# Will this change to a Trainium2 kernel pass its check?

The kernel runs 3 model parts in a row (fnetl, yuan, dsdec) on the 8 cores of one Trainium2 chip. It is written with Tile and Bass and kept as a source tree under src/, which a build step joins into one file. The check builds it, runs it in the instruction-level simulator with the race detector on, and compares the outputs with a reference. The source before the change passes.

## The change

~~~diff
--- a/src/common/banks.py
+++ b/src/common/banks.py
@@ -1,24 +1,15 @@
-from contextlib import contextmanager
 from src.common.base import F32, P
 BANK_BYTES = 2048
-SETS = {"all": tuple(range(8)), "chain": (0, 1, 2, 3, 4), "bulk": (5, 6, 7)}
+BANKS = 8
 class Banks:
     def __init__(self, pool):
-        self.pool, self.turn, self.now = pool, dict.fromkeys(SETS, 0), "all"
-    def use(self, name):
-        self.now = name
-    @contextmanager
-    def using(self, name):
-        before, self.now = self.now, name
-        yield
-        self.now = before
+        self.pool, self.turn = pool, 0
     def take(self, shape, dtype=F32):
         n = 4 if dtype == F32 else 2
         for s in shape[1:]:
             n *= s
         assert n <= BANK_BYTES and shape[0] <= P
-        banks = SETS[self.now]
-        bank = banks[self.turn[self.now] % len(banks)]
-        self.turn[self.now] += 1
+        bank = self.turn % BANKS
+        self.turn += 1
         return self.pool.tile(list(shape), dtype, name=f"bank{bank}", offset=BANK_BYTES * bank)
 
--- a/src/common/ordering.py
+++ b/src/common/ordering.py
@@ -1,10 +1,9 @@
 class Filler:
-    def __init__(self, pieces, banks):
-        self.pieces, self.banks = list(pieces), banks
+    def __init__(self, pieces):
+        self.pieces = list(pieces)
     def take(self, n):
-        with self.banks.using("bulk"):
-            for _ in range(min(n, len(self.pieces))):
-                self.pieces.pop(0)()
+        for _ in range(min(n, len(self.pieces))):
+            self.pieces.pop(0)()
     def rest(self):
         self.take(len(self.pieces))
 
--- a/src/schedule.py
+++ b/src/schedule.py
@@ -46,8 +46,7 @@
         with traffic(run, windows, ytraffic.NAMES + dtraffic.NAMES):
             qkv.run(tc, a, run.pool)
             run.s.advance("y_qkv")
-            a.banks.use("chain")
-            cached, bulk = Filler(cache.pieces(tc, a), a.banks), yflow.bulk_pieces(run)
+            cached, bulk = Filler(cache.pieces(tc, a)), yflow.bulk_pieces(run)
             yflow.last_tokens(run, cached)
             ftraffic.store(run)
             dflow.attention(run, cached, bulk)
--- a/src/yuan/flow.py
+++ b/src/yuan/flow.py
@@ -7,7 +7,7 @@
     for j in range(6):
         pieces += [lambda j=j: mlp.gate_b(a, pool, pipe, held, j), lambda j=j: mlp.up_b(a, pipe, held, j)]
     pieces += [lambda r=r, c=c: mlp.down_b(a, pipe, r, c) for c in range(2) for r in range(8)]
-    return Filler(pieces, a.banks)
+    return Filler(pieces)
 def last_tokens(run, cached):
     tc, nc, a, s, pool, ex = run.tc, run.nc, run.a, run.s, run.pool, run.ex
     bulk = attend.Bulk(nc, a, pool)
~~~

## Review

The diff removes the bank sets "chain" and "bulk" from Banks, so filler pieces and the main chain draw PSUM banks from one rotation. Where are banks taken, switched or wrapped in a Filler across src/?

~~~text
$ grep -rnE 'banks|Banks|Filler|\.take\(|\.rest\(|psum' src
src/schedule.py:7:from src.common.ordering import Filler
src/schedule.py:49:            a.banks.use("chain")
src/schedule.py:50:            cached, bulk = Filler(cache.pieces(tc, a), a.banks), yflow.bulk_pieces(run)
src/common/arena.py:44:    def __init__(self, plan, sbuf, banks):
src/common/arena.py:45:        self.plan, self.sbuf, self.banks, self.tiles = plan, sbuf, banks, {}
src/common/arena.py:62:        return self.banks.take(shape, dtype)
src/common/banks.py:5:class Banks:
src/common/banks.py:20:        banks = SETS[self.now]
src/common/banks.py:21:        bank = banks[self.turn[self.now] % len(banks)]
src/common/run.py:3:from src.common.banks import Banks
src/common/run.py:10:        psum = stack.enter_context(tc.tile_pool(name="banks", bufs=1, space=bass.MemoryType.PSUM))
src/common/run.py:13:        self.a = Arena(plan, sbuf, Banks(psum))
src/common/pipeline.py:22:                    g.take(self, g.out)
src/common/ordering.py:1:class Filler:
src/common/ordering.py:2:    def __init__(self, pieces, banks):
src/common/ordering.py:3:        self.pieces, self.banks = list(pieces), banks
src/common/ordering.py:5:        with self.banks.using("bulk"):
src/common/ordering.py:9:        self.take(len(self.pieces))
src/fnetl/mlp.py:7:    banks = [[a.bank((P, 4, ROWS)) for _ in range(2)] for _ in range(HT)]
src/fnetl/mlp.py:13:                chain(nc, banks[m][h][:], pairs, first=c == 0, last=c == CHUNKS - 1)
src/fnetl/mlp.py:17:            nc.scalar.activation(out, banks[m][h][:], ACT.Gelu_apprx_tanh, bias=column(a, "fnetl_b_m0up", m))
src/fnetl/dft.py:13:    banks = [a.bank((P, n, 2 * ROWS)) for n in (3, 3, 2)]
src/fnetl/dft.py:17:            steps.append((banks[k // 3][:, k % 3, :], a.at("f_x", t)[:, k::DT], a["f_turned"][:, t, :], t == 0 and k % 3 == 0))
src/fnetl/dft.py:19:    for i, bank in enumerate(banks):
src/dsdec/flow.py:16:    cached.rest()
src/dsdec/flow.py:23:    banks = []
src/dsdec/flow.py:25:        attend.scores(nc, a, banks, lo)
src/dsdec/flow.py:27:    attend.scores(nc, a, banks, 1024)
src/dsdec/flow.py:29:    normalized(nc, pool, banks, ROWS, SCALE)
src/dsdec/flow.py:30:    bulk.take(2)
src/dsdec/flow.py:35:    bulk.take(2)
src/dsdec/flow.py:39:    bulk.take(8)
src/dsdec/flow.py:45:    output.gate_up(tc, a, run.pool, lambda: (bulk.take(8), yout.bulk(run, 0)), lambda: bulk.take(2))
src/dsdec/flow.py:49:    bulk.rest()
src/dsdec/attend.py:20:def scores(nc, a, banks, lo):
src/dsdec/attend.py:24:    banks.append((a["d_p"][:, lo : lo + n], bank[:]))
src/yuan/traffic.py:21:    banks = finish.own(nc, a, c)
src/yuan/traffic.py:23:    finish.rows(nc, a, banks, c)
src/yuan/flow.py:1:from src.common.ordering import Filler
src/yuan/flow.py:10:    return Filler(pieces, a.banks)
(50 lines in all)
~~~

The list shows take and rest calls of Fillers in dsdec/flow.py, cached.rest() at line 16 and bulk calls at lines 30 to 49, among the steps of a chain that passes a list banks to attend.scores. Ten lines were cut. Which sites call a.bank, with what shapes, across src/?

~~~text
$ grep -rnE '\.bank\(|bank\(' src
src/common/arena.py:61:    def bank(self, shape, dtype=F32):
src/common/rows.py:5:        bank = a.bank((n, 8, P), BF16)
src/common/consts.py:40:    bank = arena.bank((P, 2, 24), BF16)
src/common/norms.py:10:    bank = a.bank((P, n))
src/fnetl/mlp.py:7:    banks = [[a.bank((P, 4, ROWS)) for _ in range(2)] for _ in range(HT)]
src/fnetl/mlp.py:23:            bank = a.bank((P, 4, ROWS))
src/fnetl/finish.py:7:    halves = [a.bank((P, 4, P)) for _ in range(2)]
src/fnetl/dft.py:8:        bank = a.bank((P, TT, ROWS), BF16)
src/fnetl/dft.py:13:    banks = [a.bank((P, n, 2 * ROWS)) for n in (3, 3, 2)]
src/fnetl/dft.py:23:    halves = [a.bank((ROWS, 512)) for _ in range(2)]
src/fnetl/dft.py:40:    bank = a.bank((P, KC, ROWS), BF16)
src/dsdec/query.py:7:    bank = a.bank((P, KT, T))
src/dsdec/query.py:18:    bank = a.bank((P, 5, T))
src/dsdec/query.py:27:    turned = a.bank((ROT, HEADS, T))
src/dsdec/query.py:32:    latent = a.bank((P, CT, HEADS, T))
src/dsdec/output.py:9:    bank = a.bank((P, HEADS, T))
src/dsdec/output.py:15:    part = a.bank((P, KT, T))
src/dsdec/output.py:21:    bank = a.bank((P, KT, T))
src/dsdec/output.py:26:    gate, up = [a.bank((P, 6, T)) for _ in range(2)]
src/dsdec/output.py:33:    bank = a.bank((P, KT, T))
src/dsdec/output.py:39:    bank = a.bank((P, KT, T))
src/dsdec/tables.py:21:    bank = a.bank((P, 2), BF16)
src/dsdec/newkey.py:8:    bank = a.bank((B, 8, KVC), BF16)
src/dsdec/newkey.py:22:    bank = a.bank((P, CT + 1, 4), BF16)
src/dsdec/newkey.py:28:    key = a.bank((ROT, B))
src/dsdec/normed.py:8:    total = a.bank((T, 1))
src/dsdec/cache.py:6:    bank = a.bank((P, ST, P), BF16)
src/dsdec/cache.py:13:    bank = a.bank((ROT, ST, P), BF16)
src/dsdec/cache.py:19:    bank = a.bank((P, HEADS, CT, P), BF16)
src/dsdec/attend.py:22:    bank = a.bank((ROWS, n))
src/dsdec/attend.py:26:    turned = a.bank((P, ST, ROWS), BF16)
src/dsdec/attend.py:31:    last = a.bank((B, ROWS))
src/dsdec/attend.py:34:    bank = a.bank((P, CT, B, 16))
src/yuan/tables.py:19:        bank = a.bank((P, 320), BF16)
src/yuan/mlp.py:14:    total = a.bank((rows, cols))
src/yuan/mlp.py:28:    bank = a.bank((P, 6, 64))
src/yuan/mlp.py:35:    bank, half = a.bank((P, 256)), pool.tile([P, 256], F32, name="y_tanhb")
src/yuan/mlp.py:40:    bank = a.bank((P, 256))
src/yuan/mlp.py:44:    bank = a.bank((P, KT, T - BULK))
src/yuan/mlp.py:53:        bank = a.bank((P, hi - lo))
(54 lines in all)
~~~

The grep gave 40 of its 54 lines, six of them in src/yuan/mlp.py. The Filler built at src/yuan/flow.py line 10 holds pieces named mlp.gate_b and mlp.up_b in the diff. Does a bank stay open from one piece to the next?

~~~text
$ cat -n src/yuan/mlp.py | sed -n '1,62p'
1	from src.common.base import ALU, F32, P, block_of
2	from src.common.consts import EPS, column
3	from src.common.gates import silu_times, tanh_of, times
4	from src.common.norms import rsqrt, spread
5	from src.common.pe import chain
6	from src.common.pipeline import Group, copy_to
7	from src.yuan.config import BULK, BULK_CUT, D, GROUPS, HID, KT, T
8	H2 = {"a": "y_h2a", "b": "y_xallb"}
9	SLOTS = [(r, m) for r in range(8) for m in range(2)]
10	def rms(tc, a, pool, g, meanwhile):
11	    nc = tc.nc
12	    n = GROUPS[g][1]
13	    rows, cols = min(n, P), (n + P - 1) // P
14	    total = a.bank((rows, cols))
15	    for i in range(cols):
16	        chain(nc, total[:, i : i + 1], [(a[f"y_stall{g}"][:, P * i : P * i + rows], a["onesf"][:8, 0:1])])
17	    compact = pool.tile([rows, cols], F32, name=f"y_rms{g}")
18	    rsqrt(nc, a, compact[:], total[:], 1.0 / D, EPS)
19	    meanwhile()
20	    return spread(nc, a, pool, compact, n)
21	def scale(tc, a, g, everywhere, slots):
22	    for r, m in slots:
23	        gain = column(a, "yuan_g_m", 2 * block_of(r) + m)
24	        tc.nc.vector.scalar_tensor_tensor(a[H2[g]][:, r, m, :], a[f"y_xall{g}"][:, r, m, :], gain, everywhere[:], ALU.mult, ALU.mult)
25	def products(a, w, g, j):
26	    return [(a.at(w, 2 * block_of(r) + m)[:, HID[j] : HID[j] + P], a[H2[g]][:, r, m, :]) for r, m in SLOTS]
27	def half_a(nc, a, w):
28	    bank = a.bank((P, 6, 64))
29	    for j in range(6):
30	        chain(nc, bank[:, j, :], products(a, w, "a", j))
31	    return bank
32	def hidden_a(nc, a, pool, gate, up):
33	    silu_times(nc, pool, a["y_hid"][:, :, 256:], gate[:], up[:], "y_a")
34	def gate_b(a, pool, pipe, held, j):
35	    bank, half = a.bank((P, 256)), pool.tile([P, 256], F32, name="y_tanhb")
36	    held[j] = bank, half
37	    pipe.run(f"gate_b{j}", [Group(bank, bank[:], products(a, "y_wg", "b", j), tanh_of(half[:]))], [half])
38	def up_b(a, pipe, held, j):
39	    gate, half = held.pop(j)
40	    bank = a.bank((P, 256))
41	    take = times(half[:], gate[:], a["y_hid"][:, j, :256])
42	    pipe.run(f"up_b{j}", [Group(bank, bank[:], products(a, "y_wu", "b", j), take)], [half, gate, a["y_hid"]])
43	def down_a(nc, a):
44	    bank = a.bank((P, KT, T - BULK))
45	    for o in range(KT):
46	        chain(nc, bank[:, o, :], ((a.block("y_wd", j, o // 2, o % 2), a["y_hid"][:, j, BULK:]) for j in range(6)))
47	    nc.vector.tensor_copy(a["y_pa"][:], bank[:])
48	def down_b(a, pipe, r, c):
49	    lo, hi = BULK_CUT[c : c + 2]
50	    part, b = a[f"y_partb{c}"], block_of(r)
51	    groups = []
52	    for m in range(2):
53	        bank = a.bank((P, hi - lo))
54	        pairs = [(a.block("y_wd", j, b, m), a["y_hid"][:, j, lo:hi]) for j in range(6)]
55	        groups.append(Group(bank, bank[:], pairs, copy_to(part[:, r, m, :], m == 0)))
56	    pipe.run(f"down_b{c}_{r}", groups, [part])
~~~

The first grep put the bulk.take and bulk.rest calls at src/dsdec/flow.py lines 30 to 49, between the steps of the chain. Which chain banks are held over a bulk.take there?

~~~text
$ cat -n src/dsdec/flow.py | sed -n '1,60p'
1	from src.common.softmax import normalized
2	from src.dsdec import attend, newkey, output, query
3	from src.dsdec import traffic as out
4	from src.dsdec.config import ROWS, SCALE
5	from src.yuan import finish as yfinish, mlp as ymlp
6	from src.yuan import traffic as yout
7	def attention(run, cached, bulk):
8	    tc, nc, a, s, pool, ex = run.tc, run.nc, run.a, run.s, run.pool, run.ex
9	    query.enter(tc, a, pool, lambda: None)
10	    s.advance("d_in")
11	    ex.wait("x2_b", "sums_b")
12	    spread = {}
13	    query.run(tc, a, lambda: spread.update(b=ymlp.rms(tc, a, pool, "b", lambda: None)))
14	    out.queries(run)
15	    ymlp.scale(tc, a, "b", spread["b"], ymlp.SLOTS[:8])
16	    cached.rest()
17	    s.advance("d_q")
18	    ex.wait("queries")
19	    s.gate("query", a["d_qrecv"][:], "d_q")
20	    attend.gather_queries(nc, a)
21	    newkey.rows(tc, a, pool)
22	    ymlp.scale(tc, a, "b", spread["b"], ymlp.SLOTS[8:])
23	    banks = []
24	    for lo in (0, 512):
25	        attend.scores(nc, a, banks, lo)
26	    newkey.columns(tc, a)
27	    attend.scores(nc, a, banks, 1024)
28	    s.advance("d_kv")
29	    normalized(nc, pool, banks, ROWS, SCALE)
30	    bulk.take(2)
31	    s.advance("d_attn")
32	    attend.context(nc, a)
33	    out.contexts(run)
34	    s.advance("d_ctx")
35	    bulk.take(2)
36	    ex.wait("contexts")
37	    output.mix(tc, a)
38	    out.x4(run)
39	    bulk.take(8)
40	    s.advance("d_mix")
41	    ex.wait("x4")
42	    s.gate("x4", a["parts_in"][:], "d_mix")
43	def mlp(run, bulk):
44	    tc, a, s = run.tc, run.a, run.s
45	    output.gate_up(tc, a, run.pool, lambda: (bulk.take(8), yout.bulk(run, 0)), lambda: bulk.take(2))
46	    s.advance("d_gu")
47	    output.down(run.nc, a)
48	    out.y2(run)
49	    bulk.rest()
50	    yout.bulk(run, 1)
51	    s.advance("d_down")
52	    yout.bulk_rows(run, 0, lambda: yfinish.tail(tc, a, run.outs[1]))
53	    output.final(tc, a, run.outs[2])
54	    yout.bulk_rows(run, 1)
~~~

In src/yuan/mlp.py, gate_b stores its bank in held and up_b reads it later, so a gate bank stays open between pieces; src/dsdec/flow.py line 45 passes bulk.take(8) into output.gate_up. That grep put gate and up banks at output.py line 26. Are both still open when those callbacks run?

~~~text
$ cat -n src/dsdec/output.py | sed -n '1,60p'
1	from src.common.base import ALU, P
2	from src.common.gates import silu_times
3	from src.common.pe import chain
4	from src.common.rows import to_rows
5	from src.dsdec.config import B, CT, HEADS, HID, KT, T
6	from src.dsdec.normed import rms_columns
7	def mix(tc, a):
8	    nc = tc.nc
9	    bank = a.bank((P, HEADS, T))
10	    ctx = a["d_ctxall"][:].rearrange("p r (c b) h -> p r c b h", b=B)
11	    for h in range(HEADS):
12	        out = bank[:, h, :].rearrange("p (r b) -> p r b", b=B)
13	        chain(nc, out, ((a["d_wuv"][:, c, h, :], ctx[:, :, c, :, h]) for c in range(CT)))
14	    nc.vector.tensor_copy(a["d_mix"][:], bank[:])
15	    part = a.bank((P, KT, T))
16	    for o in range(KT):
17	        chain(nc, part[:, o, :], ((a.block("d_wo", h, o // 2, o % 2), a["d_mix"][:, h, :]) for h in range(HEADS)))
18	    nc.vector.tensor_copy(a["d_opart"][:], part[:])
19	def gate_up(tc, a, pool, first, second):
20	    nc = tc.nc
21	    bank = a.bank((P, KT, T))
22	    pairs = [(a["ident"][:], a["d_x"][:])] + [(a["ident"][:], a["parts_in"][:, r, :, :]) for r in range(8)]
23	    chain(nc, bank[:], pairs)
24	    nc.vector.tensor_copy(a["d_x4"][:], bank[:])
25	    rms_columns(nc, a, pool, a["d_x4"][:], a["d_h4"][:], "dsdec_g_m", first)
26	    gate, up = [a.bank((P, 6, T)) for _ in range(2)]
27	    for bank, w in ((gate, "d_wg"), (up, "d_wu")):
28	        for j in range(6):
29	            chain(nc, bank[:, j, :], ((a.at(w, k)[:, HID[j] : HID[j] + P], a["d_h4"][:, k, :]) for k in range(KT)))
30	    silu_times(nc, pool, a["d_hid"][:], gate[:], up[:], "d_a")
31	    second()
32	def down(nc, a):
33	    bank = a.bank((P, KT, T))
34	    for o in range(KT):
35	        chain(nc, bank[:, o, :], ((a.block("d_wd", j, o // 2, o % 2), a["d_hid"][:, j, :]) for j in range(6)))
36	    nc.vector.tensor_copy(a["d_part"][:], bank[:])
37	def final(tc, a, out):
38	    nc = tc.nc
39	    bank = a.bank((P, KT, T))
40	    chain(nc, bank[:], ((a["ident"][:], a["d_pall"][:, r, :, :]) for r in range(8)))
41	    nc.vector.tensor_tensor(a["d_yT"][:], bank[:], a["d_x4"][:], ALU.add)
42	    to_rows(nc, a, a["d_yT"], a["d_y"], T, (nc.vector.tensor_copy, nc.scalar.copy))
43	    nc.sync.dma_start(out=out[:, :], in_=a["d_y"][:])
~~~

The held banks in src/yuan/mlp.py go through the pieces built at src/yuan/flow.py, which the diff also edits. The first grep showed the Filler at its line 10. Which pieces stand in which order, and where does last_tokens take from the cached Filler?

~~~text
$ cat -n src/yuan/flow.py | sed -n '1,60p'
1	from src.common.ordering import Filler
2	from src.yuan import attend, mlp, oproj
3	from src.yuan import traffic as out
4	def bulk_pieces(run):
5	    a, pool, pipe, held = run.a, run.pool, run.pipe, {}
6	    pieces = []
7	    for j in range(6):
8	        pieces += [lambda j=j: mlp.gate_b(a, pool, pipe, held, j), lambda j=j: mlp.up_b(a, pipe, held, j)]
9	    pieces += [lambda r=r, c=c: mlp.down_b(a, pipe, r, c) for c in range(2) for r in range(8)]
10	    return Filler(pieces, a.banks)
11	def last_tokens(run, cached):
12	    tc, nc, a, s, pool, ex = run.tc, run.nc, run.a, run.s, run.pool, run.ex
13	    bulk = attend.Bulk(nc, a, pool)
14	    bank = attend.last_scores(nc, a)
15	    bulk.scores(0)
16	    attend.last_mix(nc, a, attend.last_weights(nc, a, pool, bank))
17	    out.mix(run, "a")
18	    for i in range(2):
19	        bulk.weights(i)
20	    bulk.mix(0)
21	    s.advance("y_attn")
22	    ex.wait("mix_a")
23	    oproj.residual(nc, a, "a", oproj.products(nc, a, "a"))
24	    out.x2(run, "a")
25	    for i in range(2, 4):
26	        bulk.weights(i)
27	    bulk.mix(1)
28	    out.mix(run, "b")
29	    s.advance("y_o")
30	    ex.wait("x2_a", "sums_a")
31	    mlp.scale(tc, a, "a", mlp.rms(tc, a, pool, "a", lambda: None), mlp.SLOTS)
32	    gate = mlp.half_a(nc, a, "y_wg")
33	    ex.wait("mix_b")
34	    s.gate("x2", a["y_mallb"][:], "y_o")
35	    bank = oproj.products(nc, a, "b")
36	    up = mlp.half_a(nc, a, "y_wu")
37	    oproj.residual(nc, a, "b", bank)
38	    mlp.hidden_a(nc, a, pool, gate, up)
39	    s.advance("y_gu")
40	    mlp.down_a(nc, a)
41	    out.x3(run)
42	    out.x2(run, "b")
43	    cached.take(5)
44	    s.advance("y_down")
45	    ex.wait("x3")
46	    s.gate("x3", a["parts_in"][:], "y_down")
~~~

In src/dsdec/output.py the gate and up banks are consumed at line 30 before second() at line 31; first goes into rms_columns. In src/yuan/flow.py cached.take(5) is line 43, and gate_b is followed by its up_b. How does pipe.run order a group's matmuls and its reader (src/common/pipeline.py line 22, from the first grep)?

~~~text
$ cat -n src/common/pipeline.py | sed -n '1,60p'
1	class Group:
2	    def __init__(self, bank, out, pairs, take=None, first=True, last=True):
3	        self.bank, self.out, self.pairs, self.take, self.first, self.last = bank, out, list(pairs), take, first, last
4	class Pipeline:
5	    def __init__(self, tc):
6	        self.tc, self.nc = tc, tc.nc
7	        self.filled = tc.alloc_semaphore("pipe_filled")
8	        self.acted = tc.alloc_semaphore("pipe_acted")
9	        self.moved = tc.alloc_semaphore("pipe_moved")
10	    def run(self, name, groups, written=()):
11	        self.counts = {"pe": 0, "act": 0, "dve": 0}
12	        done, inputs = {}, {}
13	        with self.tc.tile_critical(name=name, done=done):
14	            for g in groups:
15	                for k, (lhsT, rhs) in enumerate(g.pairs):
16	                    start, stop = g.first and k == 0, g.last and k == len(g.pairs) - 1
17	                    inst = self.nc.tensor.matmul(g.out, lhsT=lhsT, rhs=rhs, start=start, stop=stop)
18	                    inputs.update({ap.tensor.name: ap.tensor for ap in (lhsT, rhs)})
19	                inst.then_inc(self.filled, 1)
20	                self.counts["pe"] += 1
21	                if g.take:
22	                    g.take(self, g.out)
23	            ends = [(self.filled, "pe"), (self.acted, "act"), (self.moved, "dve")]
24	            ends = [(sem, self.counts[e]) for sem, e in ends if self.counts[e]]
25	            done[ends[0]] = [t[:] for t in inputs.values()]
26	            for key in ends:
27	                done[key] = done.get(key, []) + [t[:] for t in [g.bank for g in groups] + list(written)]
28	    def act(self, trace):
29	        self.nc.scalar.wait_ge(self.filled, self.counts["pe"])
30	        trace(self.nc.scalar).then_inc(self.acted, 1)
31	        self.counts["act"] += 1
32	    def dve(self, trace, moved=None):
33	        self.nc.vector.wait_ge(self.filled, self.counts["pe"])
34	        if moved is not None:
35	            self.nc.vector.wait_ge(self.moved, moved)
36	        trace(self.nc.vector).then_inc(self.moved, 1)
37	        self.counts["dve"] += 1
38	def copy_to(dst, on_act):
39	    def take(pipe, out):
40	        if on_act:
41	            pipe.act(lambda e: e.copy(dst, out))
42	        else:
43	            pipe.dve(lambda e: e.tensor_copy(dst, out))
44	    return take
~~~

gate_up passes first, which contains bulk.take(8), to rms_columns at src/dsdec/output.py line 25; the a.bank grep showed a total bank at src/dsdec/normed.py line 8. Is that bank, or another, still to be read once the callback has taken its eight pieces?

~~~text
$ cat -n src/dsdec/normed.py | sed -n '1,40p'
1	from src.common.base import ACT, ALU, F32, P
2	from src.common.consts import EPS, columns
3	from src.common.norms import rsqrt, spread
4	from src.common.pe import chain
5	from src.dsdec.config import D, KT, T
6	def rms_columns(nc, a, pool, x, out, gain, meanwhile):
7	    nc.scalar.activation(a["d_sq"][:], x, ACT.Square)
8	    total = a.bank((T, 1))
9	    chain(nc, total[:], ((a["d_sq"][:, k, :], a["ones"][:, 0:1]) for k in range(KT)))
10	    scaled = pool.tile([P, KT, T], F32, name="d_scaled")
11	    g = columns(a, gain).unsqueeze(2).to_broadcast([P, KT, T])
12	    nc.vector.tensor_tensor(scaled[:], x, g, ALU.mult)
13	    r = pool.tile([T, 1], F32, name="d_rms")
14	    rsqrt(nc, a, r[:], total[:], 1.0 / D, EPS)
15	    meanwhile()
16	    everywhere = spread(nc, a, pool, r, T)
17	    nc.vector.tensor_tensor(out, scaled[:], everywhere[:].unsqueeze(1).to_broadcast([P, KT, T]), ALU.mult)
~~~

mlp.rms and rms_columns both rest on spread or rsqrt from common/norms.py, imported at src/yuan/mlp.py line 4, and the a.bank grep showed a bank there at line 10. Where is that bank taken and read, relative to the callbacks, and who holds the result that mlp.scale reads later from spread["b"]?

~~~text
$ cat -n src/common/norms.py | sed -n '1,40p'
1	from src.common.base import ACT, ALU, BF16, F32, P
2	from src.common.pe import chain
3	def rsqrt(nc, a, out, value, scale, eps):
4	    nc.vector.tensor_scalar(out, value, scale, eps, ALU.mult, ALU.add)
5	    power = a["power"][: out.shape[0], :]
6	    if out.shape[-1] > 1:
7	        power = power.to_broadcast(list(out.shape))
8	    nc.gpsimd.tensor_tensor(out, out, power, ALU.pow)
9	def spread(nc, a, pool, r, n):
10	    bank = a.bank((P, n))
11	    for i in range(0, n, P):
12	        w = min(P, n - i)
13	        diag = pool.tile([w, w], F32, name=f"spread_{w}")
14	        nc.vector.tensor_scalar(diag[:], a["ident"][:w, :w], r[:w, i // P : i // P + 1], None, ALU.mult)
15	        chain(nc, bank[:, i : i + w], [(a["onesf"][:w, :], diag[:])])
16	    return bank
17	def layer_stats(nc, a, pool, halves, rows, eps):
18	    raw = pool.tile([rows, 6 * len(halves)], F32, name="ln_raw")
19	    for i, half in enumerate(halves):
20	        nc.vector.bn_stats(raw[:, 6 * i : 6 * i + 6], half)
21	    agg = pool.tile([rows, 2], F32, name="ln_agg")
22	    nc.vector.bn_aggr(agg[:], raw[:])
23	    rstd = pool.tile([rows, 1], F32, name="ln_rstd")
24	    rsqrt(nc, a, rstd[:], agg[:, 1:2], 1.0, eps)
25	    return agg[:, 0:1], rstd[:]
26	def rms_rows(nc, a, pool, row, rows, width, eps):
27	    junk = pool.tile([rows, width], BF16, name="rms_junk")
28	    total = pool.tile([rows, 1], F32, name="rms_total")
29	    nc.scalar.activation(junk[:], row, ACT.Square, accum_out=total[:])
30	    rstd = pool.tile([rows, 1], F32, name="rms_rstd")
31	    rsqrt(nc, a, rstd[:], total[:], 1.0 / width, eps)
32	    return rstd[:]
~~~

src/common/norms.py lines 10 and 16 show spread returning a PSUM bank, so spread["b"], filled at src/dsdec/flow.py line 13, is read at lines 15 and 22 across cached.rest() at line 16. In src/yuan/flow.py five pieces left earlier. How many pieces and banks does cache.pieces, named in the diff, still put between those two reads?

~~~text
$ cat -n src/dsdec/cache.py | sed -n '1,50p'
1	from src.common.base import BF16, P
2	from src.common.pe import flip
3	from src.dsdec.config import B, CT, HEADS, ROT, ST
4	def latents(tc, a, b, c):
5	    nc = tc.nc
6	    bank = a.bank((P, ST, P), BF16)
7	    for t in range(ST):
8	        flip(nc, bank[:, t, :], a.at("d_lat", b)[:, t, c::CT], a["ident"][:])
9	    out = a.at("d_latT", b)[:, c, :].rearrange("p (t s) -> p t s", t=ST)
10	    (nc.vector.tensor_copy if c % 2 and b else nc.scalar.copy)(out, bank[:])
11	def ropes(tc, a, b):
12	    nc = tc.nc
13	    bank = a.bank((ROT, ST, P), BF16)
14	    for t in range(ST):
15	        flip(nc, bank[:, t, :], a["d_rotn"][:, b, t, :], a["ident"][:])
16	    nc.vector.tensor_copy(a["d_rotT"][:, b, :].rearrange("p (t s) -> p t s", t=ST), bank[:])
17	def up_keys(tc, a):
18	    nc = tc.nc
19	    bank = a.bank((P, HEADS, CT, P), BF16)
20	    for h in range(HEADS):
21	        for c in range(CT):
22	            flip(nc, bank[:, h, c, :], a["d_wuk"][:, c, h, :], a["ident"][:])
23	    nc.scalar.copy(a["d_wukT"][:].rearrange("p h (c e) -> p h c e", c=CT), bank[:])
24	def pieces(tc, a):
25	    out = [lambda: up_keys(tc, a)] + [lambda b=b, c=c: latents(tc, a, b, c) for b in range(B) for c in range(CT)]
26	    return out + [lambda b=b: ropes(tc, a, b) for b in range(B)]
~~~

src/dsdec/cache.py lines 24 to 26 show 1 + B*CT + B pieces, each taking one bank; five leave at src/yuan/flow.py line 43, so B*CT + B - 4 remain at cached.rest(). What values have B and CT, and which banks do query.run after its callback and newkey.rows take around the two reads of spread["b"]?

~~~text
$ grep -rnE '^[A-Z][A-Za-z, ]* = |meanwhile|a\.bank\(\((P, 5|ROT, HEADS|P, CT, HEADS|B, 8|P, CT \+ 1|ROT, B|P, KT, T\)\))|query\.py.*def|^def (run|enter|rows|columns|turn|rope|latent|absorb|lat)|^    (nope|down|up|latent|rotate|rope|first|during|then|between)[a-z_]*\(' src/dsdec
src/dsdec/query.py:5:def enter(tc, a, pool, meanwhile):
src/dsdec/query.py:7:    bank = a.bank((P, KT, T))
src/dsdec/query.py:15:    rms_columns(nc, a, pool, a["d_x"][:], a["d_h"][:], "dsdec_g_a", meanwhile)
src/dsdec/query.py:16:def run(tc, a, meanwhile):
src/dsdec/query.py:18:    bank = a.bank((P, 5, T))
src/dsdec/query.py:26:    meanwhile()
src/dsdec/query.py:27:    turned = a.bank((ROT, HEADS, T))
src/dsdec/query.py:32:    latent = a.bank((P, CT, HEADS, T))
src/dsdec/traffic.py:1:NAMES = ("queries", "contexts", "x4")
src/dsdec/traffic.py:2:WINDOWS = ("d_qrecv", "d_ctxall")
src/dsdec/traffic.py:3:ENDS = ("y2",)
src/dsdec/config.py:1:T = 24
src/dsdec/config.py:2:D = 2048
src/dsdec/config.py:3:KT = D // 128
src/dsdec/config.py:4:B = 3
src/dsdec/config.py:5:S = 1024
src/dsdec/config.py:6:ST = S // 128
src/dsdec/config.py:7:C = 512
src/dsdec/config.py:8:CT = C // 128
src/dsdec/config.py:9:ROT = 64
src/dsdec/config.py:10:HEADS = 2
src/dsdec/config.py:11:HIDC = 5472 // 8
src/dsdec/config.py:12:HID = (0, 128, 256, 384, 512, HIDC - 128)
src/dsdec/config.py:13:TWICE = 640 - HID[5]
src/dsdec/config.py:14:SCALE = 0.072168784
src/dsdec/config.py:15:ROWS = 96
src/dsdec/config.py:16:KVC = (C + ROT) // 8
src/dsdec/config.py:17:QCOLS = CT * HEADS * B + HEADS * B
src/dsdec/config.py:18:SEND = QCOLS + B
src/dsdec/output.py:15:    part = a.bank((P, KT, T))
src/dsdec/output.py:21:    bank = a.bank((P, KT, T))
src/dsdec/output.py:33:    bank = a.bank((P, KT, T))
src/dsdec/output.py:39:    bank = a.bank((P, KT, T))
src/dsdec/newkey.py:6:def rows(tc, a, pool):
src/dsdec/newkey.py:8:    bank = a.bank((B, 8, KVC), BF16)
src/dsdec/newkey.py:20:def columns(tc, a):
src/dsdec/newkey.py:22:    bank = a.bank((P, CT + 1, 4), BF16)
src/dsdec/newkey.py:28:    key = a.bank((ROT, B))
src/dsdec/plan.py:4:SPEC = {
src/dsdec/plan.py:65:def latents(s, ins, b):
(46 lines in all)
~~~

B = 3 and CT = 4 give 1 + 12 + 3 = 16 pieces, 11 after five; with turned and latent (query.py lines 27 and 32) and the bank of newkey.rows (newkey.py line 8) 14 banks follow spread["b"] before line 22 reads it, against eight in the new rotation. When a new tile takes an offset in use, does the library wait for its release, and what of a later read of the old tile?

~~~text
$ grep -rnE '(releas|overlap|deadlock|evict|reus|stale).*(tile|slot|pool|offset|read|wait)|(tile|slot|pool|offset).*(releas|deadlock|evict|overlap|stale)' docs
(library or docs, not printed)
~~~

The docs grep pointed to docs/trainium-docs/programming-models/02-tile.md lines 48 and 246: tiles placed by offset may overlap, Tile makes the first write of a tile wait for the last use of the tiles written earlier on the same bytes, and the release of a tile depends on all its accessors. Whether Tile may move the reads at src/dsdec/flow.py line 22 ahead was not shown. Does the check find the cycle around spread["b"]?

## Verdict

1. The change puts chain and filler tiles in one rotation of eight banks; before, the chain used 0-4 and fillers 5-7.
2. spread (norms.py 10, 16) returns a PSUM bank. src/dsdec/flow.py line 13 keeps it as spread["b"]; scale reads it on the vector engine at lines 15 and 22 (yuan/mlp.py 24).
3. Before: turned, latent (query.py 27, 32) and newkey.rows (newkey.py 8) took three later chain banks, so five sufficed. cached.rest() used 5-7.
4. Now: B = 3, CT = 4 give 1 + 12 + 3 = 16 cache pieces; 16 - 5 = 11 remain at line 16. The spread bank has turn k, turned k+1, latent k+2, the pieces k+3 to k+13. Turn k+8 is the sixth remaining piece, latents(2, 1), on the same bank.
5. Its first flip must wait for the release, thus for the line 22 reads. Its copy is on the vector engine (cache.py 10) and precedes line 22 there in source order. PE waits for the vector engine, and the vector engine for PE.
6. Weighed: the documented wait makes this likely a deadlock rather than a bad read. Open: whether Tile may hoist line 22, and what advance("d_q") and the "queries" wait pin.
7. Elsewhere: gate_b's bank is read by the next piece, up_b; rms_columns reads total before its callback (normed.py 14-15); gate and up are read before second() (output.py 30-31). The banks of scores and of yuan/flow.py lines 14 and 32-38 were not counted and stay open.

Forecast: deadlock.

## The check

~~~text
tile_stack_fnetl_yuan_dsdec.py: 48 modules, 1645 lines
E   concourse.bass_interp.DeadlockException: Deadlock detected!
E   Tile bank6_2168 (needed by I-2169, InstMatmult from src/common/pe.py:9) is waiting for a slot of tag 'offset=12288 bytes=2048 bufs=1 align_bytes=32' of pool 'banks' (bufs=1); all of that tag's slots are held by bank6_2086.
E   If the tiles on a line above must be live at the same time, raise bufs= for their tag or give some of them another tag.
E   If tiles on the same bytes must be live at the same time, give one of them other bytes, for example with offset= or a larger ring window.
Core 0 deadlocked waiting for tile slot bank6_2168 (space=PSUM, bytes=262144, tag=Some("offset=12288 bytes=2048 bufs=1 align_bytes=32_banks_98")) in I-2169
(cores stuck: [0]; every core's waits and its program are in check.log)
1 failed
~~~

## Finding the cause

The run stopped at the build with a tile slot deadlock, as forecast: bank6_2168 waits for bank6_2086 on PSUM offset 12288, needed by a matmul at pe.py line 9. The message does not say whether bank6_2086 is the spread["b"] bank. Which source lines of check.log name it and the frames of the waiting matmul?

~~~text
$ grep -rnE 'bank6_2086|bank6_2168|I-2169|src/(yuan|dsdec|common|schedule)[a-z_/.]*py:[0-9]+: in|flow\.py:[0-9]+' check.log
2:Core 0, ins I-2170, InstMatmult from src/common/pe.py:9 deadlocked waiting for instruction I-2169, InstMatmult from src/common/pe.py:9 to start in instruction I-2170
3:Core 0, ins I-2171, InstMatmult from src/common/pe.py:9 deadlocked waiting for instruction I-2169, InstMatmult from src/common/pe.py:9 to start in instruction I-2171
5:Core 0, ins I-2172, InstMatmult from src/common/pe.py:9 deadlocked waiting for instruction I-2169, InstMatmult from src/common/pe.py:9 to start in instruction I-2172
9:Core 0, ins I-2173, InstMatmult from src/common/pe.py:9 deadlocked waiting for instruction I-2169, InstMatmult from src/common/pe.py:9 to start in instruction I-2173
13:Core 0, ins I-2174, InstMatmult from src/common/pe.py:9 deadlocked waiting for instruction I-2169, InstMatmult from src/common/pe.py:9 to start in instruction I-2174
19:Core 0, ins I-2175, InstMatmult from src/common/pe.py:9 deadlocked waiting for instruction I-2169, InstMatmult from src/common/pe.py:9 to start in instruction I-2175
23:Core 0, ins I-2176, InstMatmult from src/common/pe.py:9 deadlocked waiting for instruction I-2169, InstMatmult from src/common/pe.py:9 to start in instruction I-2176
31:Core 0, ins I-2177, InstTensorCopy from src/dsdec/cache.py:10 deadlocked waiting for instruction I-2169, InstMatmult from src/common/pe.py:9 to complete in instruction I-2177
351:Core 0, ins I-2315, InstMatmult from src/common/pe.py:7 deadlocked waiting for instruction I-2169, InstMatmult from src/common/pe.py:9 to start in instruction I-2315
355:Core 0, ins I-2316, InstMatmult from src/common/pe.py:7 deadlocked waiting for instruction I-2169, InstMatmult from src/common/pe.py:9 to start in instruction I-2316
359:Core 0, ins I-2317, InstMatmult from src/common/pe.py:7 deadlocked waiting for instruction I-2169, InstMatmult from src/common/pe.py:9 to start in instruction I-2317
362:Core 0, ins I-2318, InstMatmult from src/common/pe.py:7 deadlocked waiting for instruction I-2169, InstMatmult from src/common/pe.py:9 to start in instruction I-2318
368:Core 0, ins I-2319, InstMatmult from src/common/pe.py:7 deadlocked waiting for instruction I-2169, InstMatmult from src/common/pe.py:9 to start in instruction I-2319
373:Core 0, ins I-2320, InstMatmult from src/common/pe.py:7 deadlocked waiting for instruction I-2169, InstMatmult from src/common/pe.py:9 to start in instruction I-2320
379:Core 0, ins I-2321, InstMatmult from src/common/pe.py:7 deadlocked waiting for instruction I-2169, InstMatmult from src/common/pe.py:9 to start in instruction I-2321
383:Core 0, ins I-2322, InstMatmult from src/common/pe.py:7 deadlocked waiting for instruction I-2169, InstMatmult from src/common/pe.py:9 to start in instruction I-2322
390:Core 0, ins I-2323, InstMatmult from src/common/pe.py:7 deadlocked waiting for instruction I-2169, InstMatmult from src/common/pe.py:9 to start in instruction I-2323
[cut]
~~~

The log puts the waiting matmul I-2169 in a transpose of d_lat.2, copied by cache.py line 10 on the vector engine; the forecast sixth piece fits. These lines did not show what reads bank6_2086. Which instructions of the log have bank6_2086 as an operand, in particular scalar_tensor_tensor reads after I-2169?

~~~text
$ grep -rnE '(I-20[89][0-9]|I-2[12][0-9][0-9]).*sym_ap\(bank6_2086\)|norms.py:1[0-9].*bank6|tile_follow.*bank6_2086|(in|out)=\[[^]]*bank6_2086' check.log
(nothing)
~~~

The log shows no operand line for bank6_2086, so its readers are not shown there. The file yuan/mlp.py line 24 is where spread["b"] is read. Do lines of check.log name src/yuan/mlp.py:24 among the blocked instructions?

~~~text
$ grep -rnE 'mlp\.py:24 deadlocked|norms\.py:1[0-9] deadlocked|cache\.py:10 deadlocked waiting for instruction I-2169|I-20(8[0-9]|9[0-9]).*(Matmult|ScalarTensor|TensorScalar).*(mlp|norms|pe)\.py|of tag|newkey\.py:[0-9]+ deadlocked waiting for instruction I-2(1[6-9]|2[0-9])[0-9]' check.log
31:Core 0, ins I-2177, InstTensorCopy from src/dsdec/cache.py:10 deadlocked waiting for instruction I-2169, InstMatmult from src/common/pe.py:9 to complete in instruction I-2177
262:Core 0, ins I-2279, InstTensorCopy from src/dsdec/newkey.py:12 deadlocked waiting for instruction I-2272, InstMatmult from src/common/pe.py:9 to complete in instruction I-2279
263:Core 0, ins I-2279, InstTensorCopy from src/dsdec/newkey.py:12 deadlocked waiting for instruction I-2276, InstMatmult from src/common/pe.py:9 to complete in instruction I-2279
264:Core 0, ins I-2279, InstTensorCopy from src/dsdec/newkey.py:12 deadlocked waiting for instruction I-2273, InstMatmult from src/common/pe.py:9 to complete in instruction I-2279
265:Core 0, ins I-2279, InstTensorCopy from src/dsdec/newkey.py:12 deadlocked waiting for instruction I-2277, InstMatmult from src/common/pe.py:9 to complete in instruction I-2279
266:Core 0, ins I-2279, InstTensorCopy from src/dsdec/newkey.py:12 deadlocked waiting for instruction I-2270, InstMatmult from src/common/pe.py:9 to complete in instruction I-2279
267:Core 0, ins I-2279, InstTensorCopy from src/dsdec/newkey.py:12 deadlocked waiting for instruction I-2274, InstMatmult from src/common/pe.py:9 to complete in instruction I-2279
268:Core 0, ins I-2279, InstTensorCopy from src/dsdec/newkey.py:12 deadlocked waiting for instruction I-2271, InstMatmult from src/common/pe.py:9 to complete in instruction I-2279
269:Core 0, ins I-2279, InstTensorCopy from src/dsdec/newkey.py:12 deadlocked waiting for instruction I-2275, InstMatmult from src/common/pe.py:9 to complete in instruction I-2279
270:Core 0, ins I-2279, InstTensorCopy from src/dsdec/newkey.py:12 deadlocked waiting for instruction I-2267, InstTensorCopy from src/dsdec/attend.py:9 to start in instruction I-2279
271:Core 0, ins I-2281, InstTensorCopy from src/dsdec/newkey.py:13 deadlocked waiting for instruction I-2279, InstTensorCopy from src/dsdec/newkey.py:12 to complete in instruction I-2281
272:Core 0, ins I-2281, InstTensorCopy from src/dsdec/newkey.py:13 deadlocked waiting for instruction I-2268, InstTensorCopy from src/dsdec/attend.py:11 to start in instruction I-2281
273:Core 0, ins I-2284, InstActivation from src/dsdec/newkey.py:16 deadlocked waiting for instruction I-2279, InstTensorCopy from src/dsdec/newkey.py:12 to complete in instruction I-2284
274:Core 0, ins I-2284, InstActivation from src/dsdec/newkey.py:16 deadlocked waiting for instruction I-2281, InstTensorCopy from src/dsdec/newkey.py:13 to start in instruction I-2284
278:Core 0, ins I-2288, InstTensorScalarPtr from src/dsdec/newkey.py:19 deadlocked waiting for instruction I-2279, InstTensorCopy from src/dsdec/newkey.py:12 to complete in instruction I-2288
279:Core 0, ins I-2288, InstTensorScalarPtr from src/dsdec/newkey.py:19 deadlocked waiting for instruction I-2287, InstTensorTensor from src/common/norms.py:8 to complete in instruction I-2288
[cut]
~~~

Log lines 281 to 288 show the eight line 22 reads at yuan/mlp.py:24, I-2289 to I-2296, queued on the vector engine behind newkey.py:19. Making them before cached.rest() would end the bank's life early. Through H2 at mlp.py line 8, scale at line 24 writes y_xallb in place: where else in src/ is that name used?

~~~text
$ grep -rnE 'xallb|y_xall|spread\[|"d_q"|H2\[' src
src/schedule.py:18:          "d_in", "d_q", "d_kv", "d_attn", "d_ctx", "d_mix", "d_gu", "d_down", "b_rows", "d_out", "end")
src/common/places.py:2:    "f_w_down.0": 0, "f_cen": 0, "y_xallb": 0, "d_pall": 0, "f_w_down.1": 4096, "y_n": 4096, "y_recvb1": 6144,
src/common/places.py:24:    "d_wu.3": 157952, "y_resin": 160512, "f_x.0": 161792, "f_x.1": 163840, "y_xalla": 164096, "f_x.2": 165888,
src/dsdec/query.py:11:        steps.append((bank[:, 2 * b : 2 * b + 2, :], a["ident"][:], a["y_xalla"][:, r, :, 40:], r == 0))
src/dsdec/flow.py:15:    ymlp.scale(tc, a, "b", spread["b"], ymlp.SLOTS[:8])
src/dsdec/flow.py:17:    s.advance("d_q")
src/dsdec/flow.py:19:    s.gate("query", a["d_qrecv"][:], "d_q")
src/dsdec/flow.py:22:    ymlp.scale(tc, a, "b", spread["b"], ymlp.SLOTS[8:])
src/dsdec/plan.py:18:    p.add("d_latT", (P, B, CT, S), ("y_down", "d_q", "d_q"), "d_attn", parts=B)
src/dsdec/plan.py:19:    p.add("d_rotn", (P, B, ST, ROT), "d_in", "d_q")
src/dsdec/plan.py:20:    p.add("d_rotT", (ROT, B, S), "d_q", "d_attn")
src/dsdec/plan.py:22:    p.add("d_wukT", (P, HEADS, C), "y_down", "d_q")
src/dsdec/plan.py:24:    p.add("d_wq", (P, KT, HEADS * 192), "y_gu", "d_q", parts=2)
src/dsdec/plan.py:25:    p.add("d_wkv", (P, KT * KVC + P - KVC), "y_gu", "d_q")
src/dsdec/plan.py:38:    p.add("d_qn", (P, HEADS, T), "d_q", "d_q")
src/dsdec/plan.py:39:    p.add("d_qr", (P, T), "d_q", "d_q")
src/yuan/traffic.py:4:WINDOWS = ("y_malla", "y_xalla", "y_mallb", "y_xallb", "y_stallb", "y_stalla", "parts_in")
src/yuan/traffic.py:9:    run.ex.gather(f"x2_{g}", run.a[f"y_xall{g}"][:], run.a[f"y_x{g}"][:], "R p m t -> S p R m t")
src/yuan/mlp.py:8:H2 = {"a": "y_h2a", "b": "y_xallb"}
src/yuan/mlp.py:24:        tc.nc.vector.scalar_tensor_tensor(a[H2[g]][:, r, m, :], a[f"y_xall{g}"][:, r, m, :], gain, everywhere[:], ALU.mult, ALU.mult)
src/yuan/mlp.py:26:    return [(a.at(w, 2 * block_of(r) + m)[:, HID[j] : HID[j] + P], a[H2[g]][:, r, m, :]) for r, m in SLOTS]
src/yuan/plan.py:49:    p.add("y_xalla", (P, 8, 2, 64), "y_qkv", "d_mix")
src/yuan/plan.py:50:    p.add("y_xallb", (P, 8, 2, 256), "y_qkv", "d_mix")
src/yuan/plan.py:55:    p.add("y_pa", (P, KT, NEXT), "y_down", "d_q")
~~~

The grep shows y_xallb declared once (yuan/plan.py line 50, y_qkv to d_mix) and no name of it between flow.py lines 16 and 21; the in-place scale can therefore likely move up. Does the kernel pass when both halves of the scale read spread["b"] before cached.rest() takes its 11 banks?

The build names bank6_2168, needed by I-2169, a transpose of d_lat.2, waiting for offset 12288 held by bank6_2086. That holder is likely spread["b"]: src/dsdec/flow.py line 13 takes it, and line 22 still reads it. After it come turned, latent and 11 cache pieces; its turn plus 8 is the sixth piece, latents(2, 1), which copies d_lat.2 through the vector engine. I-2177 of cache.py line 10 waits for I-2169, and the reads I-2289 to I-2296 of mlp.py line 24 are behind it in the vector engine's order, I-2289 directly behind I-2288 of newkey.py line 19. The merging of SETS into BANKS = 8 set this off; the chain formerly took only three banks in that span.

~~~diff
--- a/src/dsdec/flow.py
+++ b/src/dsdec/flow.py
@@ -12,14 +12,13 @@
     spread = {}
     query.run(tc, a, lambda: spread.update(b=ymlp.rms(tc, a, pool, "b", lambda: None)))
     out.queries(run)
-    ymlp.scale(tc, a, "b", spread["b"], ymlp.SLOTS[:8])
+    ymlp.scale(tc, a, "b", spread["b"], ymlp.SLOTS)
     cached.rest()
     s.advance("d_q")
     ex.wait("queries")
     s.gate("query", a["d_qrecv"][:], "d_q")
     attend.gather_queries(nc, a)
     newkey.rows(tc, a, pool)
-    ymlp.scale(tc, a, "b", spread["b"], ymlp.SLOTS[8:])
     banks = []
     for lo in (0, 512):
         attend.scores(nc, a, banks, lo)
~~~

The kernel likely builds and passes. All sixteen scale steps then stand ahead of the cache copies on the vector engine, so the bank is free when latents(2, 1) asks for it. The remaining risk is another bank held across a filler, which would show as a further slot deadlock.

~~~text
tile_stack_fnetl_yuan_dsdec.py: 48 modules, 1644 lines
Relative error of output 0 in the simulator: 3.906e-03
Relative error of output 1 in the simulator: 7.314e-03
Relative error of output 2 in the simulator: 7.977e-03
1 passed
~~~

The fix was run again with one part left out at a time (lines of the changed kernel):
- src/dsdec/flow.py:15: needed; without it: E   AssertionError: relative error 1.944122e-01 > 2e-2 in output 1
- src/dsdec/flow.py:22: needed; without it: E   concourse.bass_interp.DeadlockException: Deadlock detected!

## Why

spread in src/common/norms.py returns a PSUM bank, kept as spread["b"] and, before the fix, still read at src/dsdec/flow.py line 22. In one rotation of eight banks, turned, latent and six pieces of cached.rest() lead back to that bank at latents(2, 1). Its copy (cache.py line 10) and the line 22 reads use the vector engine, copy first in source order. The build's deadlock fits: I-2169 waits for the slot held by bank6_2086, and I-2177, that copy, for I-2169. No printed line names bank6_2086 as spread["b"]; with the whole scale at line 15 the kernel passed, with line 22 kept it deadlocked again.

In these runs the kernel deadlocked where a filler piece got the bank of spread["b"] ahead of its last read in source order, and passed with separate bank sets or with the whole scale, last read included, before cached.rest().

Read before the verdict: src/yuan/mlp.py:1-62, src/dsdec/flow.py:1-60, src/dsdec/output.py:1-60, src/yuan/flow.py:1-60, src/common/pipeline.py:1-60, src/dsdec/normed.py:1-40, src/common/norms.py:1-40, src/dsdec/cache.py:1-50.
